# Will this change to a Trainium2 kernel pass its check?

The kernel runs 3 model parts in a row (ditxl, bertb, codegen350) on the 8 cores of one Trainium2 chip. It is written with Tile and Bass and kept as a source tree under src/, which a build step joins into one file. The check builds it, runs it in the instruction-level simulator with the race detector on, and compares the outputs with a reference. The source before the change passes.

## The change

~~~diff
--- a/src/bertb/config.py
+++ b/src/bertb/config.py
@@ -9,5 +9,5 @@
 B_V, B_O, G_A, B_A, B_DOWN, G_M, B_M, B_Q, B_K = 0, 6, 12, 18, 24, 30, 36, 42, 44
 C_GA, C_BA, C_UP, C_DOWN, ROWS = 46, 54, 62, 66, 74
 BROWS, WQKV, WO = 18, 20, 23
-WUP, WDN = (26, 27, 28, 29), (30, 32, 33, 34)
+WUP, WDN = (25, 26, 27, 28), (30, 32, 33, 34)
 
--- a/src/codegen350/config.py
+++ b/src/codegen350/config.py
@@ -5,5 +5,5 @@
 EPS = 1e-5
 PIECE = 24
 GROUP = 8
-KEYS = (31, 35, 24, 25)
+KEYS = (31, 35, 24, 29)
 
--- a/src/common/attn.py
+++ b/src/common/attn.py
@@ -96,7 +96,7 @@
     dve.reciprocal(a.rec[:], o[:, :, a.e : a.e + 1]).then_inc(s.at_mix, 1)
     dve.wait_ge(s.at_mix, a.b["mix"] + 2 * h + 1)
     dve.tensor_mul(a.mix[:, :, a.e * h : a.e * h + a.e], o[:, :, : a.e], a.rec[:].to_broadcast([128, n, a.e])).then_inc(s.at_mix, 1)
-def second_half(k, a, extra={}):
+def second_half(k, a, first=None, second=None):
     n = a.n
     row(k, a, 0, 1)
     empty_row(k, a, 0, 1, k.act)
@@ -105,7 +105,6 @@
         maximum(k, a, 1, i)
         t_tile(k, a, 0, i)
         exp(k, a, 0, i)
-        extra.get(i, lambda: None)()
         if i:
             pv(k, a, 0, i - 1)
     row(k, a, 1, 0)
@@ -113,9 +112,13 @@
     pv(k, a, 0, n - 1)
     row(k, a, 1, 1)
     empty_row(k, a, 1, 1, k.dve)
+    if first:
+        first()
     for i in range(n):
         t_tile(k, a, 1, i)
         exp(k, a, 1, i)
+        if i == 1 and second:
+            second()
         if i:
             pv(k, a, 1, i - 1)
         else:
--- a/src/ditxl/heads.py
+++ b/src/ditxl/heads.py
@@ -28,6 +28,5 @@
     attn.row(k, a, 0, 0)
     attn.empty_row(k, a, 0, 0, k.act)
     pe.wait_ge(s.qv_act, 2)
-    attn.second_half(k, a, {
-        0: lambda: mod.second_sums(k, bank), 1: lambda: (mod.second_rest(k, bank), columns.second_biases(k)), 3: lambda: mod.second_rows(k, bank)})
+    attn.second_half(k, a, lambda: (mod.second_sums(k, bank), mod.second_rest(k, bank)), lambda: (columns.second_biases(k), mod.second_rows(k, bank)))
 
--- a/src/ditxl/load.py
+++ b/src/ditxl/load.py
@@ -7,11 +7,13 @@
     act.dma_start(t.d_cond[1:2, :16], g("cond")[:, 128:144]).then_inc(k.s.rows_m, 16)
     act.dma_start(t.d_rows1[:], g("b_mod")[0 : 2 * c.D].rearrange("(n p) -> n p", p=128)).then_inc(k.s.rows_1, 16)
 def short_rows(k):
-    t, g = k.t, lambda n: k.ins["ditxl_" + n].rearrange("(k p) n -> p k n", p=128)
-    for engine, x, i, n, sem in ((k.act, 3, 0, "q", k.s.w_q), (k.pool, 5, 2, "v", k.s.w_v)):
-        load = c.X[x]
-        engine.wait_ge(k.ring[load % RING], 16 * (load // RING + 1))
-        engine.dma_start(t.d_wqkv[:, i], g("w_" + n)).then_inc(sem, 16)
+    t, g, x = k.t, lambda n: k.ins["ditxl_" + n].rearrange("(k p) n -> p k n", p=128), c.X[3]
+    k.act.wait_ge(k.ring[x % RING], 16 * (x // RING + 1))
+    k.act.dma_start(t.d_wqkv[:, 0], g("w_q")).then_inc(k.s.w_q, 16)
+def late_rows(k):
+    g = k.ins["ditxl_w_v"].rearrange("(k p) n -> p k n", p=128)
+    k.pool.wait_ge(k.s.x_m1, 16)
+    k.pool.dma_start(k.t.d_wqkv[:, 2], g).then_inc(k.s.w_v, 16)
 def rows(k):
     t, sp, g = k.t, k.sp, lambda n: k.ins["ditxl_" + n]
     sp.wait_ge(k.s.su_pool, 2)
@@ -31,6 +33,7 @@
     x, wm, one = g("x").rearrange("(p j) d -> p j d", j=c.NT), g("w_mod"), 128 * c.M1
     tile = lambda j: (t.d_x[:, j, :], x[:, j, :])
     issue(k, c.X[0], [tile(0), tile(1), (t.d_wm1[:], wm[0:128, :one]), (t.d_wm1b[:], wm[128:144, :one]), tile(2), tile(3), tile(4), tile(5)])
+    k.sp.wait_ge(k.s.x_m1, 16)
     issue(k, c.WK, [(t.d_wqkv[:, 1], g("w_k").rearrange("(k p) n -> p k n", p=128))])
 def second(k):
     t, g = k.t, lambda n: k.ins["ditxl_" + n]
--- a/src/ditxl/out.py
+++ b/src/ditxl/out.py
@@ -14,6 +14,5 @@
         act.copy(t.d_out[:, u, 128 * f0 : 128 * (f0 + n)], ps[:, : 128 * n]).then_inc(s.ro_act, 1)
     h = c.HALVES[u]
     k.pool.wait_ge(s.ro_act, 2 * u + 2)
-    k.pool.wait_ge(s.x_hand_c, exchange.RECV)
     exchange.to_rank0(k, lambda r: k.y0[384 * h + c.L * r : 384 * h + c.L * (r + 1), :], t.d_out[:, u, :], (s.x_y0_0, s.x_y0_1)[u], s.sent0, s.own0)
 
--- a/src/schedule.py
+++ b/src/schedule.py
@@ -18,6 +18,7 @@
     load.short_rows(k)
     columns.first_biases(k, 6)
     mod.first(k, 7)
+    load.late_rows(k)
 def start(k):
     k.act.preload_act_table_set("exp_and_others")
     setup.constants(k)
@@ -35,18 +36,15 @@
     bqkv.columns(k, 4)
     oproj.project(k, 0), oproj.ln2_start(k, 0), oproj.ln2_end(k, 0), oproj.send_h2(k, 0)
     oproj.project(k, 1)
-    keys.turns(k, 0, (1, 2, 3))
-    keys.turned(k, k.pe, 3)
     up.up(k, 0)
     oproj.ln2_start(k, 1)
     up.up(k, 1)
-    oproj.ln2_end(k, 1)
+    oproj.ln2_end(k, 1), oproj.send_h2(k, 1)
     k.act.preload_act_table(ACT.Gelu_apprx_tanh)
     up.up(k, 2)
     bqkv.fixed(k)
     down.residual(k, 0)
     down.down(k, 0, 0, 6)
-    oproj.send_h2(k, 1)
     down.down(k, 0, 6, 9)
     down.total(k, 0, 0), bqkv.hand_over(k, 0)
     down.total(k, 0, 1), bqkv.hand_over(k, 1)
@@ -58,6 +56,9 @@
     bheads.run(k, lambda: (down.total(k, 0, 2), boproj.residual(k)))
     boproj.send_mix(k, 8)
     up.late(k, 3, 1)
+    k.pe.wait_ge(k.s.at_mix, 8)
+    keys.turns(k, 0, (0, 4, 5))
+    keys.turned(k, k.pe, 3)
     boproj.project(k)
     up.late(k, 4, 2)
     boproj.ln_start(k)
@@ -76,10 +77,10 @@
     ff.ln_start(k)
     down.down(k, 1, 0, 2)
     ff.ln_end(k)
-    down.down(k, 1, 2, 3)
     cqkv.hand_over(k)
+    k.pool.wait_ge(k.s.x_hand_c, exchange.RECV)
     out.rows(k, 0)
-    down.down(k, 1, 3, 7)
+    down.down(k, 1, 2, 7)
     rot.rotation(k, 5)
     k.pe.wait_ge(k.s.bd_act, 5)
     k.pe.wait_ge(k.s.ro_act, 1)
--- a/src/stream_order.py
+++ b/src/stream_order.py
@@ -10,17 +10,17 @@
     b.rows(k)
     b.first(k)
     g.rows(k)
-    g.keys(k, 2), g.keys(k, 3)
+    g.keys(k, 2)
     wait(s.x_mix0, RECV)
     b.up(k, 0)
     wait(s.at_pv, 2)
     wait(s.x_h2_02, RECV)
-    b.up(k, 1), b.up(k, 2)
+    b.up(k, 1)
     wait(s.x_hand1, RECV)
     wait(s.op_pe, 10)
-    b.up(k, 3), b.down(k, 0), g.keys(k, 0), b.down(k, 1)
+    b.up(k, 2), b.up(k, 3), g.keys(k, 3), b.down(k, 0), g.keys(k, 0)
     wait(s.x_bmix, RECV)
-    b.down(k, 2)
+    b.down(k, 1), b.down(k, 2)
     wait(s.rd_pe, 3)
     b.down(k, 3)
     wait(s.bo_pe, 3)
~~~

## Review

The diff moves piece indices in WUP and KEYS, moves waits for x_hand_c, and replaces the extra hooks of second_half. From src/schedule.py: in what order do the moved calls stand?

~~~text
$ cat -n src/schedule.py | sed -n '1,80p'
1	from concourse import mybir
2	from src.bertb import ff, qkv as bqkv
3	from src.bertb import heads as bheads
4	from src.bertb import oproj as boproj
5	from src.bertb import out as bout
6	from src.codegen350 import ff as cff
7	from src.codegen350 import keys, rot, scores
8	from src.codegen350 import qkv as cqkv
9	from src import stream_order as stream
10	from src.codegen350.load import COUNTS
11	from src.plan import FIRST, LOADED, SECOND, SUM
12	from src.common import exchange, setup
13	from src.common.warm import warm
14	from src.ditxl import columns, down, heads, ln1, load, mod, oproj, out, own, qkv, up
15	BF, ACT = mybir.dt.bfloat16, mybir.ActivationFunctionType
16	def first_vectors(k):
17	    mod.silu(k)
18	    load.short_rows(k)
19	    columns.first_biases(k, 6)
20	    mod.first(k, 7)
21	def start(k):
22	    k.act.preload_act_table_set("exp_and_others")
23	    setup.constants(k)
24	    load.early(k)
25	    qkv.fixed(k)
26	    mod.cond(k, 7)
27	    k.act.preload_act_table_set("natural_log_exp_and_others")
28	    ln1.ln1(k, lambda: first_vectors(k), lambda: mod.first_total(k, 7))
29	    mod.apply_first(k)
30	def ditxl(k):
31	    heads.run(k)
32	    oproj.send_mix(k)
33	    mod.second_total(k, 4)
34	    own.own_rows(k, 4)
35	    bqkv.columns(k, 4)
36	    oproj.project(k, 0), oproj.ln2_start(k, 0), oproj.ln2_end(k, 0), oproj.send_h2(k, 0)
37	    oproj.project(k, 1)
38	    keys.turns(k, 0, (1, 2, 3))
39	    keys.turned(k, k.pe, 3)
40	    up.up(k, 0)
41	    oproj.ln2_start(k, 1)
42	    up.up(k, 1)
43	    oproj.ln2_end(k, 1)
44	    k.act.preload_act_table(ACT.Gelu_apprx_tanh)
45	    up.up(k, 2)
46	    bqkv.fixed(k)
47	    down.residual(k, 0)
48	    down.down(k, 0, 0, 6)
49	    oproj.send_h2(k, 1)
50	    down.down(k, 0, 6, 9)
51	    down.total(k, 0, 0), bqkv.hand_over(k, 0)
52	    down.total(k, 0, 1), bqkv.hand_over(k, 1)
53	    for m in range(3):
54	        up.late(k, m, m + 1), up.gelu(k, 1, m, m + 1)
55	    k.act.preload_act_table_set("natural_log_exp_and_others")
56	def bertb(k):
57	    bqkv.products(k), bqkv.empty(k)
58	    bheads.run(k, lambda: (down.total(k, 0, 2), boproj.residual(k)))
59	    boproj.send_mix(k, 8)
60	    up.late(k, 3, 1)
61	    boproj.project(k)
62	    up.late(k, 4, 2)
63	    boproj.ln_start(k)
64	    k.pe.wait_ge(k.s.up_act, 8)
65	    keys.turns(k, 3, (3,))
66	    boproj.ln_end(k)
67	    k.act.preload_act_table(ACT.Gelu_apprx_tanh)
68	    up.gelu(k, 1, 3, 1), up.gelu(k, 1, 4, 2)
69	    keys.turned(k, k.pe, 4)
70	    ff.up(k), ff.residual(k)
71	    k.act.preload_act_table_set("natural_log_exp_and_others")
72	    keys.turns(k, 4, (6, 7))
73	    ff.down(k)
74	    rot.ranks(k), rot.masks(k)
75	    keys.turned(k, k.pe, 6)
76	    ff.ln_start(k)
77	    down.down(k, 1, 0, 2)
78	    ff.ln_end(k)
79	    down.down(k, 1, 2, 3)
80	    cqkv.hand_over(k)
~~~

The printed order puts keys.turns (1, 2, 3) after oproj.project 1 and mod.second_total after heads.run and oproj.send_mix; the changed order moves turns behind up.late 3. From the hunk in src/ditxl/heads.py: which bank does the mod.second_ family receive, and which banks do the attention rows use beside it?

~~~text
$ cat -n src/ditxl/heads.py | sed -n '1,36p'
1	from src.common import attn
2	from src.ditxl import config as c
3	from src.ditxl import columns, mod, qkv
4	def heads(k):
5	    t = k.t
6	    zero = dict(pe=0, max=0, row=0, exp=0, pv=0, mix=0)
7	    return attn.Heads(c.NT, c.E, c.AUG, c.SCALE, (0, 2, 6), (4, 5), (t.d_qT0, t.d_qT1), (t.d_kT0, t.d_kT1), t.d_vA, t.d_pT, t.d_nmax, t.d_rec, t.d_mix, zero)
8	def run(k):
9	    a, s, pe = heads(k), k.s, k.pe
10	    tile = lambda i: (attn.s_tile(k, a, 0, i), attn.maximum(k, a, 0, i))
11	    bank = a.o_banks[1]
12	    qkv.tokens(k)
13	    columns.columns(k, 4)
14	    qkv.turn(k, 0)
15	    qkv.empty_turn(k, k.act, 0, 0), qkv.empty_turn(k, k.dve, 1, 0)
16	    qkv.turn(k, 1)
17	    qkv.empty_turn(k, k.act, 0, 1), qkv.empty_turn(k, k.act, 1, 1)
18	    pe.wait_ge(s.qt_dve, 1)
19	    tile(0)
20	    pe.wait_ge(s.qt_act, 2)
21	    tile(1)
22	    pe.wait_ge(s.qt_act, 3)
23	    tile(2)
24	    pe.wait_ge(s.co_dve, 1)
25	    qkv.v(k, 0)
26	    tile(3), tile(4), tile(5)
27	    qkv.v(k, 1)
28	    attn.row(k, a, 0, 0)
29	    attn.empty_row(k, a, 0, 0, k.act)
30	    pe.wait_ge(s.qv_act, 2)
31	    attn.second_half(k, a, {
32	        0: lambda: mod.second_sums(k, bank), 1: lambda: (mod.second_rest(k, bank), columns.second_biases(k)), 3: lambda: mod.second_rows(k, bank)})
~~~

The hunk of src/common/attn.py takes the hook calls out of the first loop of second_half: first() now stands ahead of the second loop, second() inside it. From that hunk: which PSUM banks do row, t_tile and empty_row write or read, and on which counts do they wait?

~~~text
$ cat -n src/common/attn.py | sed -n '1,80p'
1	from src.common.kernel import ACT, ALU, AX
2	class Heads:
3	    def __init__(self, n, e, aug, scale, slots, o_banks, qT, kT, vA, pT, nmax, rec, mix, base):
4	        self.n, self.e, self.aug, self.scale, self.slots, self.o_banks = n, e, aug, scale, slots, o_banks
5	        self.qT, self.kT, self.vA, self.pT, self.nmax, self.rec, self.mix = qT, kT, vA, pT, nmax, rec, mix
6	        self.b = base
7	def slot(k, a, r):
8	    return k.bank(a.slots[r % 3], 2 if a.n > 4 else 1)
9	def spans(a):
10	    return [(x, min(512, 128 * a.n - x)) for x in range(0, 128 * a.n, 512)]
11	def s_tile(k, a, h, i):
12	    s, pe, n, b = k.s, k.pe, a.n, a.b
13	    if h == 0 and i >= 3:
14	        pe.wait_ge(s.at_max, b["max"] + i - 2)
15	    elif h == 1 and i == 0:
16	        pe.wait_ge(s.at_max, b["max"] + n - 1)
17	    elif h == 1 and i == 1:
18	        pe.wait_ge(s.at_row, b["row"] + 1 + (n > 4))
19	    elif h == 1:
20	        pe.wait_ge(s.at_exp, b["exp"] + i - 1)
21	    r = i if h == 0 else n + 1 + 2 * i
22	    ps = slot(k, a, r)
23	    for x, w in spans(a):
24	        last = pe.matmul(ps[:, x : x + w], a.qT[h][:, 128 * i : 128 * i + 128], a.kT[h][:, x : x + w], start=True, stop=True)
25	    last.then_inc(s.at_pe, 1)
26	def maximum(k, a, h, i):
27	    s, dve, n = k.s, k.dve, a.n
28	    r = i if h == 0 else n + 1 + 2 * i
29	    dve.wait_ge(s.at_pe, a.b["pe"] + seen(a, r))
30	    dve.reduce_max(a.nmax[:, h * n + i : h * n + i + 1], slot(k, a, r)[:, : 128 * n], axis=AX.X, negate=True).then_inc(s.at_max, 1)
31	def parts(a):
32	    return (0, 4, a.n) if a.n > 4 else (0, 0, a.n)
33	def row(k, a, h, p):
34	    s, pe, n, b = k.s, k.pe, a.n, a.b
35	    r = n if h == 0 else 3 * n + 1
36	    first, last = parts(a)[p : p + 2]
37	    if p == 0 and h == 0:
38	        pe.wait_ge(s.at_max, b["max"] + n - 2)
39	    elif p == 0:
40	        pe.wait_ge(s.at_exp, b["exp"] + n - 1)
41	    if first == last:
42	        return
43	    pe.wait_ge(s.at_max, b["max"] + n * h + last)
44	    ps = slot(k, a, r)
45	    for i in range(first, last):
46	        mm = pe.matmul(ps[a.aug : a.aug + 1, 128 * i : 128 * i + 128], a.nmax[:, h * n + i : h * n + i + 1], k.t.ident[:], start=True, stop=True)
47	    mm.then_inc(s.at_pe, 1)
48	def empty_row(k, a, h, p, engine):
49	    n = a.n
50	    r = n if h == 0 else 3 * n + 1
51	    first, last = (128 * x for x in parts(a)[p : p + 2])
52	    if first == last:
53	        return
54	    engine.wait_ge(k.s.at_pe, a.b["pe"] + seen(a, r) - 1 + (p == 1))
55	    out, ps = a.qT[h][a.aug : a.aug + 1, first:last], slot(k, a, r)[a.aug : a.aug + 1, first:last]
56	    done = engine.copy(out, ps) if engine is k.act else engine.tensor_copy(out, ps)
57	    done.then_inc(k.s.at_row, 1)
58	def seen(a, r):
59	    more = a.n > 4
60	    return r + 1 + more * ((r >= a.n) + (r >= 3 * a.n + 1))
61	def t_tile(k, a, h, i):
62	    s, pe, n, b = k.s, k.pe, a.n, a.b
63	    if i == 0:
64	        pe.wait_ge(s.at_row, b["row"] + (h + 1) * (1 + (n > 4)))
65	    if h == 0:
66	        pe.wait_ge(s.at_max, b["max"] + n + i)
67	    elif i == 1:
68	        pe.wait_ge(s.at_exp, b["exp"] + n)
69	    elif i >= 3:
70	        pe.wait_ge(s.at_exp, b["exp"] + n + i - 2)
71	    r = n + 2 + 2 * i if h == 0 else 3 * n + 2 + i
72	    ps = slot(k, a, r)
73	    for x, w in spans(a):
74	        last = pe.matmul(ps[:, x : x + w], a.kT[h][:, 128 * i : 128 * i + 128], a.qT[h][:, x : x + w], start=True, stop=True)
75	    last.then_inc(s.at_pe, 1)
76	def exp(k, a, h, i):
77	    s, act, n = k.s, k.act, a.n
78	    r = n + 2 + 2 * i if h == 0 else 3 * n + 2 + i
79	    act.wait_ge(s.at_pe, a.b["pe"] + seen(a, r))
80	    act.activation(a.pT[:, h, i, :], slot(k, a, r)[:, : 128 * n], ACT.Exp, scale=a.scale).then_inc(s.at_exp, 1)
~~~

The diff calls mod.second_sums, mod.second_rest and mod.second_rows at new places. From src/ditxl/heads.py in the diff: which engines do these functions use, and which tiles, banks and semaphores do they touch?

~~~text
$ cat -n src/ditxl/mod.py | sed -n '1,80p'
1	from src.common import exchange
2	from src.common.kernel import ACT, ALU, BF
3	from src.common.setup import IDENT
4	from src.common.stream import RING
5	from src.ditxl import config as c
6	def cond(k, bank):
7	    t, s = k.t, k.s
8	    k.pe.wait_ge(s.su_pool, IDENT)
9	    k.pe.wait_ge(s.rows_m, 32)
10	    ps = k.bank(bank, dt=BF)[:, :2]
11	    k.pe.transpose(ps, t.d_cond[:], t.ident[:2, :2]).then_inc(s.md_pe, 1)
12	    k.dve.wait_ge(s.md_pe, 1)
13	    k.dve.tensor_copy(t.d_cc[:], ps).then_inc(s.md_dve, 1)
14	    k.act.wait_ge(s.md_dve, 1)
15	    k.act.activation(t.d_th[:], t.d_cc[:], ACT.Tanh, scale=0.5).then_inc(s.md_act, 1)
16	    k.dve.wait_ge(s.md_dve, 1)
17	    k.dve.tensor_scalar(t.d_half[:], t.d_cc[:], 0.5, None, ALU.mult).then_inc(s.md_dve, 1)
18	def silu(k):
19	    t, s = k.t, k.s
20	    k.dve.wait_ge(s.md_dve, 2)
21	    k.dve.wait_ge(s.md_act, 1)
22	    k.dve.scalar_tensor_tensor(t.d_silu[:], t.d_th[:], 1.0, t.d_half[:], ALU.add, ALU.mult).then_inc(s.md_dve, 1)
23	def sums(k, ps, w, blocks, load):
24	    t, s, pe = k.t, k.s, k.pe
25	    pe.wait_ge(k.ring[load % RING], 16 * (load // RING + 1))
26	    pe.wait_ge(s.md_dve, 3)
27	    for b in blocks:
28	        pe.matmul(ps[:, b : b + 1], w[:, 128 * b : 128 * b + 128], t.d_silu[:, 0:1], start=b == 0, stop=False, skip_group_check=True)
29	def rest(k, ps, w, n, load, mine, pe_at):
30	    t, s, pe, dve = k.t, k.s, k.pe, k.dve
31	    pe.wait_ge(k.ring[load % RING], 16 * (load // RING + 1))
32	    for b in range(n):
33	        last = pe.matmul(ps[:, b : b + 1], w[:, 128 * b : 128 * b + 128], t.d_silu[:16, 1:2], start=False, stop=True, skip_group_check=True)
34	    last.then_inc(s.md_pe, 1)
35	    dve.wait_ge(s.md_pe, pe_at + 1)
36	    dve.tensor_copy(mine[:], ps[:, :n]).then_inc(s.md_dve, 1)
37	def rows(k, ps, n, mine, out, pe_at, dve_at):
38	    t, s, pe, dve = k.t, k.s, k.pe, k.dve
39	    pe.wait_ge(s.md_dve, dve_at + 1)
40	    pe.wait_ge(s.su_pool, IDENT + 1)
41	    pe.matmul(ps[:n, :128], mine[:], t.ident_f[:], start=True, stop=True).then_inc(s.md_pe, 1)
42	    dve.wait_ge(s.md_pe, pe_at + 2)
43	    dve.tensor_copy(out[:], ps[:n, :128]).then_inc(s.md_dve, 1)
44	    k.pool.wait_ge(s.md_dve, dve_at + 2)
45	def total(k, bank, n, every, sem, dve_at):
46	    t, s, pe = k.t, k.s, k.pe
47	    pe.wait_ge(sem, exchange.RECV)
48	    pe.wait_ge(s.md_dve, dve_at + 2)
49	    for r in range(8):
50	        last = pe.matmul(k.bank(bank)[:, :n], every[:, r, :], t.ident_f[:n, :n], start=r == 0, stop=r == 7)
51	    last.then_inc(s.md_pe, 1)
52	def first(k, bank):
53	    t, ps = k.t, k.bank(bank)
54	    sums(k, ps, t.d_wm1, range(c.M1), c.WM1)
55	    rest(k, ps, t.d_wm1b, c.M1, c.WM1 + 1, t.d_m1, 1)
56	    rows(k, ps, c.M1, t.d_m1, t.d_m1r, 1, 3)
57	    exchange.gather(k, t.d_m1a[:], t.d_m1r[:], k.s.x_m1, "R b f -> S b R f")
58	def first_total(k, bank):
59	    t, s, dve = k.t, k.s, k.dve
60	    total(k, bank, c.M1, t.d_m1a, s.x_m1, 3)
61	    ps = k.bank(bank)
62	    dve.wait_ge(s.md_pe, 4)
63	    dve.wait_ge(s.b1_dve, 1)
64	    dve.tensor_add(t.d_sh1[:], ps[:, 0:9], t.d_b1[:, 0:9]).then_inc(s.md_dve, 1)
65	    dve.tensor_add(t.d_sc1[:], ps[:, 9:18], t.d_b1[:, 9:18]).then_inc(s.md_dve, 1)
66	def apply_first(k):
67	    t, s, dve, act = k.t, k.s, k.dve, k.act
68	    dve.wait_ge(s.md_dve, 7)
69	    dve.wait_ge(s.ln_ev, c.NT)
70	    act.wait_ge(s.md_dve, 7)
71	    act.wait_ge(s.ln_ev, c.NT)
72	    for j in range(c.KC):
73	        sc, sh = t.d_sc1[:, j : j + 1], t.d_sh1[:, j : j + 1]
74	        if j % 3 == 2:
75	            act.activation(t.d_hT[:, j, :], t.d_xT[:, j, :], ACT.Identity, bias=sh, scale=sc).then_inc(s.md_ha, 1)
76	        else:
77	            dve.tensor_scalar(t.d_hT[:, j, :], t.d_xT[:, j, :], sc, sh, ALU.mult, ALU.add).then_inc(s.md_h, 1)
78	def second_sums(k, bank):
79	    sums(k, k.bank(bank), k.t.d_wm2, range(c.M2), c.WM2)
80	def second_rest(k, bank):
~~~

src/ditxl/heads.py line 7 gives o_banks (4, 5), so line 11 sets bank to 5 and line 32 passes it to mod.second_sums; attn.py lines 7 to 80 place rows, s tiles and t tiles in slots 0, 2 and 6 only through slot(). The printed lines do not reach pv. From the attn.py hunk: does pv of head 1 write bank 5, and when, against the moved hooks?

~~~text
$ cat -n src/common/attn.py | sed -n '81,132p'
81	def pv(k, a, h, i):
82	    s, pe, n = k.s, k.pe, a.n
83	    pe.wait_ge(s.at_exp, a.b["exp"] + h * n + i + 1)
84	    w = a.e + 1
85	    o = k.bank(a.o_banks[h])
86	    for j in range(n):
87	        last = pe.matmul(o[:, w * j : w * j + w], a.pT[:, h, i, 128 * j : 128 * j + 128], a.vA[:, i, h, :w], start=i == 0 and j == 0, stop=i == n - 1, skip_group_check=True)
88	    if i == n - 1:
89	        last.then_inc(s.at_pv, 1)
90	def finish(k, a, h):
91	    s, dve, n, w = k.s, k.dve, a.n, a.e + 1
92	    o = k.bank(a.o_banks[h])[:, : n * w].rearrange("p (j w) -> p j w", w=w)
93	    dve.wait_ge(s.at_pv, a.b["pv"] + h + 1)
94	    if h == 1:
95	        dve.wait_ge(s.at_mix, a.b["mix"] + 2)
96	    dve.reciprocal(a.rec[:], o[:, :, a.e : a.e + 1]).then_inc(s.at_mix, 1)
97	    dve.wait_ge(s.at_mix, a.b["mix"] + 2 * h + 1)
98	    dve.tensor_mul(a.mix[:, :, a.e * h : a.e * h + a.e], o[:, :, : a.e], a.rec[:].to_broadcast([128, n, a.e])).then_inc(s.at_mix, 1)
99	def second_half(k, a, extra={}):
100	    n = a.n
101	    row(k, a, 0, 1)
102	    empty_row(k, a, 0, 1, k.act)
103	    for i in range(n):
104	        s_tile(k, a, 1, i)
105	        maximum(k, a, 1, i)
106	        t_tile(k, a, 0, i)
107	        exp(k, a, 0, i)
108	        extra.get(i, lambda: None)()
109	        if i:
110	            pv(k, a, 0, i - 1)
111	    row(k, a, 1, 0)
112	    empty_row(k, a, 1, 0, k.dve)
113	    pv(k, a, 0, n - 1)
114	    row(k, a, 1, 1)
115	    empty_row(k, a, 1, 1, k.dve)
116	    for i in range(n):
117	        t_tile(k, a, 1, i)
118	        exp(k, a, 1, i)
119	        if i:
120	            pv(k, a, 1, i - 1)
121	        else:
122	            finish(k, a, 0)
123	    pv(k, a, 1, n - 1)
124	    finish(k, a, 1)
~~~

attn.py lines 83 to 87 show it: pv of head 1 writes bank 5 after waiting on at_exp alone, and in the changed loop second() stands directly ahead of pv(1, 0). From the printed line 80 of mod.py: does second_rows read bank 5 on the vector engine, and does any wait hold PE back until that read ends?

~~~text
$ cat -n src/ditxl/mod.py | sed -n '78,110p'
78	def second_sums(k, bank):
79	    sums(k, k.bank(bank), k.t.d_wm2, range(c.M2), c.WM2)
80	def second_rest(k, bank):
81	    rest(k, k.bank(bank), k.t.d_wm2b, c.M2, c.WM2 + 1, k.t.d_m2, 4)
82	def second_rows(k, bank):
83	    t = k.t
84	    rows(k, k.bank(bank), c.M2, t.d_m2, t.d_m2r, 4, 7)
85	    exchange.gather(k, t.d_m2a[:], t.d_m2r[:], k.s.x_m2, "R b f -> S b R f")
86	def second_total(k, bank):
87	    t, s, dve = k.t, k.s, k.dve
88	    k.pe.wait_ge(s.at_mix, 2)
89	    total(k, bank, c.M2, t.d_m2a, s.x_m2, 7)
90	    b = t.d_cols
91	    dve.wait_ge(s.md_pe, 7)
92	    dve.wait_ge(s.co_dve, 3)
93	    dve.tensor_add(t.d_mod[:].rearrange("p m f -> p (m f)"), k.bank(bank)[:, : c.M2], t.d_bm[:]).then_inc(s.md_dve, 1)
94	    dve.wait_ge(s.md_dve, 10)
95	    dve.tensor_mul(t.d_mbo[:], t.d_mod[:, 0, :], b[:, c.B_O : c.B_O + 9]).then_inc(s.md_dve, 1)
96	    dve.tensor_mul(t.d_mbd[:], t.d_mod[:, 3, :], b[:, c.B_DOWN : c.B_DOWN + 9]).then_inc(s.md_dve, 1)
~~~

mod.py lines 41 to 44 and 84 show it: PE writes bank 5, DVE copies it out, and the wait on md_dve after it is on pool, not PE. The diff adds waits on x_m1 at 16 in load.py. Which lines use x_m1, at_mix, x_hand_c, w_v or w_q, and what does RECV equal?

~~~text
$ grep -rnE 'x_m1|at_mix|x_hand_c|w_v\b|w_q\b|RECV *=|c\.WK|def second_biases|second_biases' src
src/ditxl/columns.py:19:def second_biases(k):
src/ditxl/mod.py:57:    exchange.gather(k, t.d_m1a[:], t.d_m1r[:], k.s.x_m1, "R b f -> S b R f")
src/ditxl/mod.py:60:    total(k, bank, c.M1, t.d_m1a, s.x_m1, 3)
src/ditxl/mod.py:88:    k.pe.wait_ge(s.at_mix, 2)
src/ditxl/load.py:11:    for engine, x, i, n, sem in ((k.act, 3, 0, "q", k.s.w_q), (k.pool, 5, 2, "v", k.s.w_v)):
src/ditxl/load.py:34:    issue(k, c.WK, [(t.d_wqkv[:, 1], g("w_k").rearrange("(k p) n -> p k n", p=128))])
src/ditxl/qkv.py:18:    pe.wait_ge(s.w_q, 16)
src/ditxl/qkv.py:19:    pe.wait_ge(k.ring[c.WK % RING], 16 * (c.WK // RING + 1))
src/ditxl/qkv.py:34:        pe.wait_ge(s.w_v, 16)
src/ditxl/heads.py:32:        0: lambda: mod.second_sums(k, bank), 1: lambda: (mod.second_rest(k, bank), columns.second_biases(k)), 3: lambda: mod.second_rows(k, bank)})
src/ditxl/out.py:17:    k.pool.wait_ge(s.x_hand_c, exchange.RECV)
src/ditxl/oproj.py:12:    k.pool.wait_ge(s.at_mix, 4)
src/common/attn.py:95:        dve.wait_ge(s.at_mix, a.b["mix"] + 2)
src/common/attn.py:96:    dve.reciprocal(a.rec[:], o[:, :, a.e : a.e + 1]).then_inc(s.at_mix, 1)
src/common/attn.py:97:    dve.wait_ge(s.at_mix, a.b["mix"] + 2 * h + 1)
src/common/attn.py:98:    dve.tensor_mul(a.mix[:, :, a.e * h : a.e * h + a.e], o[:, :, : a.e], a.rec[:].to_broadcast([128, n, a.e])).then_inc(s.at_mix, 1)
src/common/exchange.py:2:RECV = 16
src/common/sems.py:3:    "w_q w_v b1_pe b1_dve rows_m rows_1 rows_d co_pe co_dve md_pe md_act md_dve md_h md_ha x_m1 x_m2 sd_st sd_ag sd_act ln_nm ln_ev ln_tp qk_pe qk_act qk_dve qv_pe qv_act qt_pe qt_act qt_dve own_pe own_dve "
src/common/sems.py:12:    "rows_c cr_pe cr_dve ck_pe ck_act ck_dve x_hand_c cl_pe cl_dve cl_act cq_pe cq_dve cq_act cs_pe cs_dve cs_act cf_pe cf_act cf_dve x_part x_out"
src/common/sems.py:14:NAMES = ["su_pool", "su_fix", "enda", "got0", "end", "got1", "end2", "late_q", "late_f", "late_v", "sent", "sent_h2", "sent_ff", "sent0", "own0", "sent1", "own1", "at_pe", "at_max", "at_row", "at_exp", "at_pv", "at_mix", *DITXL, *BERTB, *CODEGEN350, *STREAM]
src/stream_order.py:32:    wait(s.x_hand_c, RECV)
src/bertb/oproj.py:12:def send_mix(k, at_mix):
src/bertb/oproj.py:13:    k.pool.wait_ge(k.s.at_mix, at_mix)
src/codegen350/qkv.py:9:    exchange.gather(k, k.t.c_ya[:], k.t.b_y[:], k.s.x_hand_c, "R p k l -> S p R k l")
src/codegen350/qkv.py:16:    k.dve.wait_ge(s.x_hand_c, exchange.RECV)
~~~

exchange.py line 2 sets RECV to 16, the value that the two new x_m1 waits ask for, and printed lines 57 and 60 of mod.py hold its gather and its use in total. In the changed hook columns.second_biases stands ahead of second_rows. From columns.py line 19: which engines does it use, and does it make PE wait?

~~~text
$ cat -n src/ditxl/columns.py | sed -n '1,40p'
1	from src.common.kernel import ALU, BF
2	from src.ditxl import config as c
3	from src.ditxl.load import ROW_DMAS
4	def first_biases(k, bank):
5	    t, s = k.t, k.s
6	    k.pe.wait_ge(s.rows_1, 16)
7	    ps = k.bank(bank, dt=BF)[:, : c.M1]
8	    k.pe.transpose(ps, t.d_rows1[:], t.ident[: c.M1, : c.M1]).then_inc(s.b1_pe, 1)
9	    k.dve.wait_ge(s.b1_pe, 1)
10	    k.dve.tensor_scalar(t.d_b1[:, 9:18], ps[:, 9:18], 1.0, None, ALU.add)
11	    k.dve.tensor_copy(t.d_b1[:, 0:9], ps[:, 0:9]).then_inc(s.b1_dve, 1)
12	def columns(k, bank):
13	    t, s = k.t, k.s
14	    k.pe.wait_ge(s.rows_d, 16 * ROW_DMAS)
15	    ps = k.bank(bank, dt=BF)[:, : c.ROWS]
16	    k.pe.transpose(ps, t.d_rows[:], t.ident[: c.ROWS, : c.ROWS]).then_inc(s.co_pe, 1)
17	    k.dve.wait_ge(s.co_pe, 1)
18	    k.dve.tensor_copy(t.d_cols[:], ps).then_inc(s.co_dve, 1)
19	def second_biases(k):
20	    t, s = k.t, k.s
21	    k.dve.wait_ge(s.co_dve, 1)
22	    k.dve.tensor_copy(t.d_bm[:], t.d_cols[:, 0:36]).then_inc(s.co_dve, 1)
23	    k.dve.wait_ge(s.co_dve, 2)
24	    k.dve.tensor_scalar(t.d_bm[:, 18:27], t.d_cols[:, 18:27], 1.0, None, ALU.add).then_inc(s.co_dve, 1)
~~~

The grep pointed to exchange.py for gather, which second_rows calls after its DVE copy. From mod.py line 85: does gather put any wait on PE that would hold pv(1, 0) until the copy out of bank 5 has ended?

~~~text
$ cat -n src/common/exchange.py | sed -n '1,50p'
1	from concourse.replica_groups import CoreAddress, get_dma_mask_from_physical, logical_to_physical_core_id
2	RECV = 16
3	SENT = 16
4	TO0 = 4
5	def gather(k, every, mine, sem, pattern, sent=None):
6	    k.pool.remote_dma_broadcast_einops(every, mine, sem, sent or k.s.sent, repeat=pattern)
7	def scatter(k, every, mine, sem, pattern, sent=None):
8	    k.pool.remote_dma_broadcast_einops(every, mine, sem, sent or k.s.sent, rearrange=pattern)
9	def to_rank0(k, dst_of, src, sem, sent, own):
10	    for arm in k.pool.switch_core_id(n=128):
11	        rank = arm.logical % 8
12	        if rank == 0:
13	            k.pool.dma_start(dst_of(0), src).then_inc(own, 16)
14	            continue
15	        here = logical_to_physical_core_id(arm.logical)
16	        there = logical_to_physical_core_id(arm.logical - rank)
17	        mask, engines = get_dma_mask_from_physical(here, there), 0
18	        for bit in range(16):
19	            if mask >> bit & 1 and bin(engines).count("1") < TO0:
20	                engines |= 1 << bit
21	        peer = CoreAddress.from_physical(there)
22	        k.pool.remote_dma(dst_of(rank), src, sem, sent, peer.pnc, peer.rid, engines)
23	def wait_rank0(engine, sems, sends, sent, own):
24	    for arm in engine.switch_core_id(n=128):
25	        if arm.logical % 8:
26	            engine.wait_ge(sent, sends * TO0)
27	            continue
28	        engine.wait_ge(own, 16 * sends)
29	        for sem in sems:
30	            engine.wait_ge(sem, 7 * TO0)
~~~

The diff also changes indices in WUP and KEYS, moves keys.turns calls, and moves stream loads around the waits. From the config hunks: where are WUP, KEYS, WQKV and the stream counts used?

~~~text
$ grep -rnE 'KEYS|WUP|WDN|\bWO\b|WQKV|RING *=|def wait|COUNTS|BROWS|def issue|keys\.(turn|turns|turned)|def turn' src
src/ditxl/down.py:11:            for i in (c.WDN, c.WDN + 1):
src/ditxl/config.py:14:X, WM1, WK, WO, WM2, XO, WUP, WDN = (0, 1, 4, 5, 6, 7), 2, 8, 9, 11, 13, 15, 16
src/ditxl/up.py:9:        pe.wait_ge(k.ring[c.WUP % RING], 16 * (c.WUP // RING + 1))
src/ditxl/load.py:40:    issue(k, c.WO, [(t.d_wo[:, :5, :], wo[:, :5, :]), (t.d_wo[:, 5:, :], wo[:, 5:, :])])
src/ditxl/load.py:45:    issue(k, c.WUP, [(t.d_wup[:], kp(g("w_up"))), (t.d_wdn[:, :4, :], kp(wdn[0:512, :])), (t.d_wdn[:64, 4, :], wdn[512:576, :])])
src/ditxl/qkv.py:43:def turn(k, h):
src/ditxl/ln1.py:11:def turn(k, j):
src/ditxl/oproj.py:29:        for i in (c.WO, c.WO + 1):
src/schedule.py:10:from src.codegen350.load import COUNTS
src/schedule.py:38:    keys.turns(k, 0, (1, 2, 3))
src/schedule.py:39:    keys.turned(k, k.pe, 3)
src/schedule.py:65:    keys.turns(k, 3, (3,))
src/schedule.py:69:    keys.turned(k, k.pe, 4)
src/schedule.py:72:    keys.turns(k, 4, (6, 7))
src/schedule.py:75:    keys.turned(k, k.pe, 6)
src/schedule.py:86:    keys.turns(k, 6, (6, 7, 0))
src/schedule.py:87:    keys.turned(k, k.pe, 9)
src/schedule.py:95:    keys.turns(k, 9, (6, 7, 3))
src/schedule.py:99:    keys.turned(k, k.pe, 12)
src/schedule.py:126:        first[getattr(s, n), COUNTS[n]] = used(tensors)
src/common/stream.py:1:RING = 8
src/common/stream.py:3:def issue(k, first, loads):
src/common/stream.py:8:def issue_by_rank(k, first, count, loads_of):
src/common/exchange.py:23:def wait_rank0(engine, sems, sends, sent, own):
src/plan.py:34:C_WQKV, _ = c.wqkv(FIRST_AT)
src/plan.py:39:PLAN += C_WQKV + ROWS + B_ACTS + B_FIRST + C_ACTS + K0 + K1 + K2 + K3
src/bertb/ff.py:21:                n = c.WUP[m // 6]
src/bertb/ff.py:40:            n = c.WDN[n]
src/bertb/config.py:11:BROWS, WQKV, WO = 18, 20, 23
src/bertb/config.py:12:WUP, WDN = (26, 27, 28, 29), (30, 32, 33, 34)
src/bertb/load.py:20:    issue_by_rank(k, c.BROWS, 5, mine)
src/bertb/load.py:21:    issue(k, c.WO, [(t.b_wo[:], g("w_o").rearrange("(k p) n -> p k n", p=128))])
src/bertb/load.py:28:    issue(k, c.WUP[i], [cut(k, i)[0]])
src/bertb/load.py:30:    issue(k, c.WDN[i], [cut(k, i)[1]])
src/bertb/qkv.py:11:    for i in (c.BROWS, c.BROWS + 1):
src/bertb/qkv.py:34:        w = c.WQKV + i
src/bertb/qkv.py:62:def turn_v(k):
src/bertb/oproj.py:24:    pe.wait_ge(k.ring[c.WO % RING], 16 * (c.WO // RING + 1))
src/codegen350/config.py:8:KEYS = (31, 35, 24, 25)
src/codegen350/load.py:11:    issue(k, c.KEYS[i], [piece(k, "k_past", i, (k.t.c_k0, k.t.c_k1, k.t.c_k2, k.t.c_k3)[i])])
(45 lines in all)
~~~

columns.py lines 19 to 24 use only DVE and exchange.py lines 5 and 6 use only pool, so neither holds PE. The stream grep gave WUP, KEYS and RING, not the tiles that share memory. From keys.turns in the diff: who increments and waits in keys.py, and which piece does each turn read?

~~~text
$ grep -rnE . src/codegen350/keys.py
1:from src.common.kernel import BF
2:from src.common.stream import RING
3:from src.codegen350 import config as c
4:GROUPS = c.B // c.GROUP
5:def tile(k, b):
6:    t = k.t
7:    return (t.c_k0, t.c_k1, t.c_k2, t.c_k3)[b // c.PIECE], b % c.PIECE
8:def key_t(k, b):
9:    v, i = tile(k, b)
10:    return v[:, i, :]
11:ORDER = (6, 7, 8, 9, 10, 11, 0, 1, 2, 3, 4, 5)
12:def turn(k, r, bank):
13:    s, pe, engine = k.s, k.pe, (k.act, k.dve)[r % 2]
14:    first = c.GROUP * ORDER[r]
15:    v, i = tile(k, first)
16:    if i == 0:
17:        n = c.KEYS[first // c.PIECE]
18:        pe.wait_ge(k.ring[n % RING], 16 * (n // RING + 1))
19:    ps = k.bank(bank, dt=BF)
20:    for b in range(c.GROUP):
21:        last = pe.transpose(ps[:, 128 * b : 128 * b + 128], v[:, i + b, :], k.t.ident[:])
22:    last.then_inc(s.ck_pe, 1)
23:    engine.wait_ge(s.ck_pe, r + 1)
24:    out, src = v[:, i : i + c.GROUP, :], ps.rearrange("p (b n) -> p b n", n=128)
25:    if engine is k.act:
26:        engine.copy(out, src).then_inc(s.ck_act, 1)
27:    else:
28:        engine.tensor_copy(out, src).then_inc(s.ck_dve, 1)
29:def turns(k, first, banks):
30:    for i, bank in enumerate(banks):
31:        turn(k, first + i, bank)
32:def turned(k, engine, n):
33:    engine.wait_ge(k.s.ck_act, (n + 1) // 2)
34:    engine.wait_ge(k.s.ck_dve, n // 2)
~~~

In the printed plan.py line 39 PLAN adds K0 to K3 beside C_WQKV, ROWS, B_ACTS, B_FIRST and C_ACTS. Which offsets do the key pieces take?

~~~text
$ cat -n src/plan.py | sed -n '1,60p'
1	from concourse import mybir
2	from src.common.arena import BASE, END, run
3	from src.bertb import plan as b
4	from src.codegen350 import plan as c
5	from src.ditxl import plan as d
6	BF, F32 = mybir.dt.bfloat16, mybir.dt.float32
7	f, z = "load", "cout"
8	CONST, at = run(
9	    0,
10	    ("ident", [128, 128], BF, f, z), ("ones", [128, 128], BF, f, z), ("ident_f", [128, 128], F32, f, z), ("eps6", [128, 1], F32, f, z), ("eps5", [128, 1], F32, f, z),
11	)
12	D_COLS, at = d.columns(at)
13	B_COLS, at = b.columns(at)
14	C_CONSTS, EARLY_AT = c.consts(at)
15	EARLY, MIDDLE_AT = d.early(EARLY_AT)
16	D_FF, b_ff_at = d.ff(EARLY_AT)
17	B_FF, k0_at = b.ff(b_ff_at)
18	K0, k0_end = c.key(k0_at, 0, "oproj")
19	B_ROUND0, round0_end = b.over_round0(EARLY_AT)
20	C_RECEIVED, received_end = c.received(round0_end)
21	C_WO, _ = c.wo(EARLY_AT)
22	C_WEIGHTS, weights_end = c.weights(b_ff_at)
23	MIDDLE, ROWS_AT = d.middle(MIDDLE_AT)
24	ff_at = MIDDLE_AT + 20736
25	B_OVER_WO, over_wo_end = b.over_wo(MIDDLE_AT)
26	V012, _ = c.values(MIDDLE_AT, 0, 1, 2)
27	V3, _ = c.values(b_ff_at + 18432, 3)
28	C_VALUES = C_RECEIVED + V012 + V3 + C_WO
29	B_OVER_UP, k1_at = b.over_up(ff_at)
30	K1, k1_end = c.key(k1_at, 1, "bup")
31	ROWS, FIRST_AT = d.rows(ROWS_AT)
32	B_ACTS, acts_end = b.acts(ROWS_AT)
33	B_FIRST, k2_at = b.first(FIRST_AT)
34	C_WQKV, _ = c.wqkv(FIRST_AT)
35	C_ACTS, c_acts_end = c.acts(FIRST_AT + 13824)
36	K2, k3_at = c.key(k2_at, 2, "load")
37	K3, end = c.key(k3_at, 3, "load")
38	PLAN = CONST + D_COLS + B_COLS + C_CONSTS + EARLY + D_FF + B_FF + C_VALUES + C_WEIGHTS + MIDDLE + B_ROUND0 + B_OVER_WO + B_OVER_UP
39	PLAN += C_WQKV + ROWS + B_ACTS + B_FIRST + C_ACTS + K0 + K1 + K2 + K3
40	FREE = END - BASE - end
41	assert received_end <= EARLY_AT + 2 * 6912 and k0_end <= MIDDLE_AT and weights_end <= k0_at and over_wo_end <= ff_at and k1_end <= ff_at + 10368
42	assert c_acts_end <= k2_at and acts_end <= FIRST_AT, (c_acts_end - k2_at, acts_end - FIRST_AT)
43	assert FREE >= 0, FREE
44	LOADED = {"late_f": {"c_wup", "c_wdn"}, "late_v": {"c_v0", "c_v1", "c_v2", "c_v3", "c_wo"}}
45	LATE = LOADED["late_f"] | LOADED["late_v"]
46	NEW = {"c_nmax", "c_mrow", "c_ps", "c_dd", "c_u", "c_mix", "c_hid", "c_part", "b_out"}
47	SUM = {"c_part", "c_pr", "c_blk", "c_y", "ident"}
48	FIRST = {n for n, *_ in PLAN} - LATE - NEW - SUM | {"ident"}
49	SECOND = NEW | LATE | {"c_sb", "c_nm", "c_p", "c_xm", "c_z", "c_v", "c_hT", "c_hrow", "c_fr", "c_bdn", "ones", "ident", "b_cols", "b_y"}
~~~

keys.py lines 11 to 18 show it: turn 0 reads piece 2, whose index stays 24. plan.py shows key pieces 2 and 3 behind B_FIRST, but prints no sizes or users of those bytes, so whether the reordered loads of stream_order.py can land on tiles still in use stays open. The bank 5 hazard rests on printed lines for both sides. Does the check on the changed kernel report it?

## Verdict

1. The change moves mod.second_rows from turn 3 of the first loop of second_half to turn 1 of the second, after exp(1, 1) and directly ahead of pv(1, 0).
2. heads.py lines 7 and 11 give it bank 5; attn.py lines 85 and 87 make pv of head 1 write bank 5. In mod.py lines 41 to 43 PE writes the bank and DVE copies it out. Line 44 holds pool only; gather (exchange.py line 6) is on pool, and second_biases is on DVE.
3. Before, DVE ran maximum(1, 4) and maximum(1, 5) after that copy, and PE waited for them on at_max in row(1, 1), attn.py line 43, ahead of pv(1, 0).
4. Now those maxima precede the copy. pv(1, 0) waits only on at_exp (line 83), which ACT raises at exp(1, 0). That does not depend on the copy, which also stands behind finish(0) on DVE. The PE write and the DVE read of bank 5 are unordered. This weighs most and likely fires.
5. RECV is 16, so the x_m1 waits ask for the full gather; its other wait is in total.
6. By the changed stream order WUP 25 to 28, key piece 3 at 29 and WDN 30 fit; turn 0 reads piece 2, index 24.
7. Open: the users of banks 0, 4 and 5 at the moved turns, memory under the reordered loads, cycles through send_h2, late_rows and the moved x_hand_c wait. These weigh less.

Forecast: data race.

## The check

~~~text
tile_stack_ditxl_bertb_codegen350.py: 43 modules, 1812 lines
E   concourse.bass_interp.WorkerRaceCondition: Worker process crashed during simulation: 1 (exit code 1), 2 (exit code 1), 3 (exit code 1), 4 (exit code 1), 5 (exit code 1), 6 (exit code 1), 7 (exit code 1), 8 (exit code 1)
E   Worker 1 raised bass_rust.PsumBankConflict: PSUM bank conflict (core 0): DVE READ(banks) and the earlier PE WRITE(banks) both use PSUM bank 5, partitions 0-31, and nothing orders them: the earlier instruction is PE instruction #413 and engine DVE is only synchronized with PE instructions through #407. Two engines may not access one 2048-byte PSUM bank within the same 32-partition quadrant at the same time, reads included and whether or not their bytes overlap (here partitions 0-127 on PE and 0-35 on DVE): the bank is one single-ported RAM per partition and the hardware does not arbitrate. On trn2 the NEFF runs to completion and NRT reports TRAINIUM_NC_ERROR_TYPE_PSUM_COLLISION (NRT_EXEC_COMPLETED_WITH_ERR, code 1004), a colliding read can return corrupted data and a colliding Activation or DVE write is mostly dropped; measured for every pairing of a PE write, an Activation read or write and a DVE read or write in one block, clean across quadrants and across banks. Order the two with a semaphore wait, or put them on different banks. (neuron-cc's scheduler fences such pairs, in a p
E   Prior Instruction I-2255 :  PE Matmult out=[dt.float32@banks_set+2925:[[4096, 128], [1, 73]]] in=[dt.bfloat16@timed_kernel/d_vA_152_set+73:[[876, 128], [1, 73]], dt.bfloat16@timed_kernel/d_pT_139_set+5248:[[9216, 128], [1, 128]]] start_tensor_calc=False stop_tensor_calc=False tile_size=(128, 128) tile_position=(0, 0)  layer=timed_kernel
E   Current Instruction I-2246 : DVE TensorCopy wait:S[md_pe]>=6 out=[dt.float32@timed_kernel/d_m2r_114_set:[[128, 36], [1, 128]]] in=[dt.float32@banks_set+2560:[[4096, 36], [1, 128]]]  update:S[md_dve]++1 layer=timed_kernel
E   Prior WRITE AP: PhysicalAccessPattern(ap=[[4096, 128], [1, 73]], offset=2925, dtype=dt.float32, dynamic_ap_info=None, memref='banks', memsetref='banks_set', shape_register=None, bass_ap=None)
E   Current READ AP: PhysicalAccessPattern(ap=[[4096, 36], [1, 128]], offset=2560, dtype=dt.float32, dynamic_ap_info=None, memref='banks', memsetref='banks_set', shape_register=None, bass_ap=None)
E   Prior Instruction Traceback:
E     File "test_sim_stack_ditxl_bertb_codegen350.py", line 1161, in test_tile_stack_ditxl_bertb_codegen350
E       _rtest()
E     File "test_sim_stack_ditxl_bertb_codegen350.py", line 867, in test_tile_stack_ditxl_bertb_codegen350
E       _ret = tile_stack_ditxl_bertb_codegen350_kernel(tc, ins, outs)
E     File "src/main.py:27, in tile_stack_ditxl_bertb_codegen350_kernel
E       schedule__program(k)
E     File "src/schedule.py:131, in schedule__program
E       schedule__ditxl(k)
E     File "src/schedule.py:32, in schedule__ditxl
E       ditxl_heads__run(k)
E     File "src/ditxl/heads.py:31, in ditxl_heads__run
E       common_attn__second_half(k, a, lambda: (ditxl_mod__second_sums(k, bank), ditxl_mod__second_rest(k, bank)), lambda: (ditxl_columns__second_biases(k), ditxl_mod__second_rows(k, bank)))
E     File "src/common/attn.py:123, in common_attn__second_half
E       common_attn__pv(k, a, 1, i - 1)
E     File "src/common/attn.py:87, in common_attn__pv
E       last = pe.matmul(o[:, w * j : w * j + w], a.pT[:, h, i, 128 * j : 128 * j + 128], a.vA[:, i, h, :w], start=i == 0 and j == 0, stop=i == n - 1, skip_group_check=True)
E   Current Instruction Traceback:
E     File "test_sim_stack_ditxl_bertb_codegen350.py", line 1161, in test_tile_stack_ditxl_bertb_codegen350
E       _rtest()
E     File "test_sim_stack_ditxl_bertb_codegen350.py", line 867, in test_tile_stack_ditxl_bertb_codegen350
E       _ret = tile_stack_ditxl_bertb_codegen350_kernel(tc, ins, outs)
E     File "src/main.py:27, in tile_stack_ditxl_bertb_codegen350_kernel
E       schedule__program(k)
E     File "src/schedule.py:131, in schedule__program
E       schedule__ditxl(k)
E     File "src/schedule.py:32, in schedule__ditxl
E       ditxl_heads__run(k)
E     File "src/ditxl/heads.py:31, in ditxl_heads__run
E       common_attn__second_half(k, a, lambda: (ditxl_mod__second_sums(k, bank), ditxl_mod__second_rest(k, bank)), lambda: (ditxl_columns__second_biases(k), ditxl_mod__second_rows(k, bank)))
E     File "src/common/attn.py:121, in common_attn__second_half
E       second()
E     File "src/ditxl/heads.py:31, in <lambda>
E       common_attn__second_half(k, a, lambda: (ditxl_mod__second_sums(k, bank), ditxl_mod__second_rest(k, bank)), lambda: (ditxl_columns__second_biases(k), ditxl_mod__second_rows(k, bank)))
...
E       ditxl_mod__rows(k, k.bank(bank), ditxl_config__M2, t.d_m2, t.d_m2r, 4, 7)
E     File "src/ditxl/mod.py:43, in ditxl_mod__rows
E       dve.tensor_copy(out[:], ps[:n, :128]).then_inc(s.md_dve, 1)
E   (The other workers' errors are in this exception's `raised`, and on stderr.)
1 failed
~~~

## Finding the cause

The run reports PE instruction I-2255 in pv writing PSUM bank 5 against the DVE read I-2246 of mod.py line 43. The bank use of the moved keys.turns was left open. From bheads.run in schedule.py: which banks does bertb attention use?

~~~text
$ cat -n src/bertb/heads.py | sed -n '1,60p'
1	from src.common import attn
2	from src.bertb import config as c
3	from src.bertb import qkv
4	from src.ditxl.config import NT as N
5	BASE = dict(pe=4 * N + 4, max=2 * N, row=4, exp=2 * N, pv=2, mix=4)
6	O_BANKS = (6, 7)
7	def run(k, between):
8	    t, s, pe = k.t, k.s, k.pe
9	    a = attn.Heads(c.NT, c.E, c.AUG, c.SCALE, qkv.BANKS, O_BANKS, (t.b_qT0, t.b_qT1), (t.b_kT0, t.b_kT1), t.b_vA, t.b_pT, t.b_nmax, t.b_rec, t.b_mix, BASE)
10	    pe.wait_ge(s.bq_act, 2)
11	    pe.wait_ge(s.bq_dve, 2)
12	    for i in range(c.NT):
13	        if i == 2:
14	            qkv.turn_v(k)
15	            pe.wait_ge(s.bq_act, 4)
16	        attn.s_tile(k, a, 0, i), attn.maximum(k, a, 0, i)
17	    between()
18	    attn.row(k, a, 0, 0)
19	    attn.second_half(k, a)
~~~

The moved turns use banks 0, 4 and 5 between up.late 3 and boproj.project. From the schedule hunk: which banks do up.late and the gelu calls use in src/ditxl/up.py, and which waits guard them?

~~~text
$ cat -n src/ditxl/up.py | sed -n '1,50p'
1	from src.common import exchange
2	from src.common.kernel import ACT
3	from src.common.stream import RING
4	from src.ditxl import config as c
5	BANKS = (1, 2, 3, 6, 7)
6	def up(k, p):
7	    t, s, pe = k.t, k.s, k.pe
8	    if p == 0:
9	        pe.wait_ge(k.ring[c.WUP % RING], 16 * (c.WUP // RING + 1))
10	    pe.wait_ge(getattr(s, f"x_h2_0{p}"), exchange.RECV)
11	    for m, n in enumerate(c.CHUNKS):
12	        for j in range(3 * p, 3 * p + 3):
13	            last = pe.matmul(k.bank(BANKS[m])[:n, :384], t.d_wup[:, j, 128 * m : 128 * m + n], t.d_h2a0[:, :, j, :], start=j == 0, stop=j == c.KC - 1)
14	        if p == c.PIECES - 1:
15	            last.then_inc(s.up_pe, 1)
16	    if p == c.PIECES - 1:
17	        for m in range(5):
18	            gelu(k, 0, m, BANKS[m])
19	def gelu(k, u, m, bank):
20	    t, s, act, n = k.t, k.s, k.act, c.CHUNKS[m]
21	    act.wait_ge(s.up_pe, 5 * u + m + 1)
22	    act.activation(t.d_hid[:n, m, :], k.bank(bank)[:n, :384], ACT.Gelu_apprx_tanh, bias=t.d_cols[:n, c.B_UP + m : c.B_UP + m + 1]).then_inc(s.up_act, 1)
23	def late(k, m, bank):
24	    t, s, pe, n = k.t, k.s, k.pe, c.CHUNKS[m]
25	    if m == 0:
26	        for p in range(c.PIECES):
27	            pe.wait_ge(getattr(s, f"x_h2_1{p}"), exchange.RECV)
28	        k.act.wait_ge(s.dn_pe, 9)
29	    for j in range(c.KC):
30	        last = pe.matmul(k.bank(bank)[:n, :384], t.d_wup[:, j, 128 * m : 128 * m + n], t.d_h2a1[:, :, j, :], start=j == 0, stop=j == c.KC - 1)
31	    last.then_inc(s.up_pe, 1)
~~~

boproj.project follows the moved turns on PE. From the same hunk of src/schedule.py: which banks do boproj.residual and boproj.project use, and what do they wait for?

~~~text
$ cat -n src/bertb/oproj.py | sed -n '1,60p'
1	from src.common import exchange
2	from src.common.kernel import ALU, BF
3	from src.common.norm_t import Norm, affine, center, copies, mean_pe, scaled, variance
4	from src.common.stream import RING
5	from src.bertb import config as c
6	TURN, GROUP, STATS = 0, (4, 5), (6, 7)
7	def residual(k):
8	    t, s, dve = k.t, k.s, k.dve
9	    dve.wait_ge(s.rd_dve, 7)
10	    dve.wait_ge(s.bc_dve, 1)
11	    dve.tensor_tensor(t.b_xb[:], t.d_y[:, 0, : c.KC, :], t.b_cols[:, c.B_O : c.B_O + 6].unsqueeze(2).to_broadcast([128, c.KC, c.L]), ALU.add).then_inc(s.bo_dve, 1)
12	def send_mix(k, at_mix):
13	    k.pool.wait_ge(k.s.at_mix, at_mix)
14	    exchange.scatter(k, k.t.b_mr[:], k.t.b_mix[:], k.s.x_bmix, "R (S b) i f -> S (i b) R f")
15	def project(k):
16	    t, s, pe, dve = k.t, k.s, k.pe, k.dve
17	    ps = k.bank(TURN, dt=BF)[:, : c.KC * c.L].rearrange("p (f l) -> p f l", l=c.L)
18	    pe.wait_ge(s.x_bmix, exchange.RECV)
19	    for f in range(c.KC):
20	        last = pe.transpose(ps[:, f, :], t.b_mr[:, f, :], t.ident[: c.L, : c.L])
21	    last.then_inc(s.bo_pe, 1)
22	    dve.wait_ge(s.bo_pe, 1)
23	    dve.tensor_tensor(t.b_mT[:], ps, t.b_cols[:, c.B_V : c.B_V + 6].unsqueeze(2).to_broadcast([128, c.KC, c.L]), ALU.add).then_inc(s.bo_dve, 1)
24	    pe.wait_ge(k.ring[c.WO % RING], 16 * (c.WO // RING + 1))
25	    pe.wait_ge(s.bo_dve, 2)
26	    for g in range(2):
27	        out = k.bank(GROUP[g])[:, : 3 * c.L]
28	        for m in range(3):
29	            f = 3 * g + m
30	            for j in range(c.KC):
31	                last = pe.matmul(out[:, c.L * m : c.L * m + c.L], t.b_wo[:, j, 128 * f : 128 * f + 128], t.b_mT[:, j, :], start=j == 0, stop=j == c.KC - 1)
32	        last.then_inc(s.bo_pe, 1)
33	        dve.wait_ge(s.bo_pe, 2 + g)
34	        f = slice(3 * g, 3 * g + 3)
35	        dve.tensor_tensor(t.b_r[:, f, :], out.rearrange("p (f l) -> p f l", l=c.L), t.b_xb[:, f, :], ALU.add).then_inc(s.bo_dve, 1)
36	def ln(k):
37	    t, s = k.t, k.s
38	    return Norm(t.b_r[:], t.b_rb[:], t.b_c[:], t.b_sq[:], t.b_rstd[:], t.b_t[:], t.eps5[:], c.D, STATS, (s.bo_pe, s.bo_dve, s.bo_act), {"pe": 3, "dve": 2, "act": 0})
39	def ln_start(k):
40	    m = ln(k)
41	    copies(k, m, 2), mean_pe(k, m, 2), center(k, m, 2)
42	def ln_end(k):
43	    m, t = ln(k), k.t
44	    variance(k, m, 2), scaled(k, m, 2), affine(k, m, 2, t.b_x1[:], t.b_cols[:, c.G_A : c.G_A + 6], t.b_cols[:, c.B_A : c.B_A + 6])
~~~

Bertb oproj.py shows TURN 0 and GROUP (4, 5), and the changed schedule has keys.turned on PE ahead of boproj.project, which fits the moved turns. Earlier users of banks 0, 4 and 5 were not all read. Does one PE wait on md_dve, placed after second_rows, clear the conflict in bank 5?

The message names PE instruction I-2255 of pv (attn.py line 87), which writes PSUM bank 5, and DVE TensorCopy I-2246 (mod.py line 43), which reads it. The change put second() directly ahead of pv(1, 0). That pv waits only on at_exp, while the copy stands behind finish(0) on DVE, so PE can overwrite the bank first. Before, maximum(1, 4) and maximum(1, 5) followed the copy on DVE, and row(1, 1) made PE wait for them. The moved hook in src/ditxl/heads.py set it off. On md_dve, second_rest's copy follows a count of 7 and raises it to 8 (rows waits dve_at + 1 with dve_at 7), and the copy of second_rows raises it to 9, the value pool waits for in mod.py line 44.

~~~diff
--- a/src/ditxl/heads.py
+++ b/src/ditxl/heads.py
@@ -28,5 +28,5 @@
     attn.row(k, a, 0, 0)
     attn.empty_row(k, a, 0, 0, k.act)
     pe.wait_ge(s.qv_act, 2)
-    attn.second_half(k, a, lambda: (mod.second_sums(k, bank), mod.second_rest(k, bank)), lambda: (columns.second_biases(k), mod.second_rows(k, bank)))
+    attn.second_half(k, a, lambda: (mod.second_sums(k, bank), mod.second_rest(k, bank)), lambda: (columns.second_biases(k), mod.second_rows(k, bank), pe.wait_ge(s.md_dve, 9)))
 
~~~

The bank 5 conflict between pv and the DVE copy likely disappears, with no deadlock, since finish(0) needs only pv of head 0, which stands earlier on PE. The whole check likely passes; the memory and banks of the other moved calls were not fully read and remain the risk.

~~~text
tile_stack_ditxl_bertb_codegen350.py: 43 modules, 1812 lines
Relative error of output 0 in the simulator: 2.491e-03
Relative error of output 1 in the simulator: 5.698e-03
Relative error of output 2 in the simulator: 7.306e-03
1 passed
~~~

## Why

The change calls mod.second_rows in the second loop of second_half, directly ahead of pv(1, 0). Both use PSUM bank 5: DVE copies it into d_m2r (src/ditxl/mod.py line 43), and pv on PE writes it after waiting on at_exp, which does not depend on that copy. The check stopped with a PSUM bank conflict between these two instructions. With pe.wait_ge(s.md_dve, 9) after second_rows as the one addition, the check passed. In the source before, maximum(1, 4) and maximum(1, 5) followed the copy on DVE, and row(1, 1) made PE wait on at_max for them before pv(1, 0). Here, bank 5 failed where PE's overwrite had no wait reaching the DVE copy, and held where PE first waited on a count raised by that copy or by DVE work after it.

Read before the verdict: src/schedule.py:1-80, src/ditxl/heads.py:1-36, src/common/attn.py:1-80, src/ditxl/mod.py:1-80, src/common/attn.py:81-132, src/ditxl/mod.py:78-110, src/ditxl/columns.py:1-40, src/common/exchange.py:1-50, src/plan.py:1-60.
